# Will this change to a Trainium2 kernel pass its check?

The kernel runs 3 model parts in a row (switch, bloom560, glmedge) on the 8 cores of one Trainium2 chip. It is written with Tile and Bass and kept as a source tree under src/, which a build step joins into one file. The check builds it, runs it in the instruction-level simulator with the race detector on, and compares the outputs with a reference. The source before the change passes.

## The change

~~~diff
--- a/src/bloom560/outproj.py
+++ b/src/bloom560/outproj.py
@@ -17,8 +17,7 @@
     for lo, hi in HALVES:
         for r in range(8):
             last = nc.tensor.matmul(a.ps[:, lo:hi], a.got2[:, r, :], a.wo2[:, r, lo:hi], start=False, stop=r == 7, skip_group_check=True)
-            if r == 7 or not ticks:
-                ticks.append(k.pe(last))
+        ticks.append(k.pe(last))
     return ticks
 def norm(k, ticks):
     nc, a, pe, v, s, dve, act = k.nc, k.a, k.pe, k.nc.vector, k.nc.scalar, k.dve, k.act
--- a/src/bloom560/sections.py
+++ b/src/bloom560/sections.py
@@ -2,7 +2,8 @@
 from src.common.kernel import ACTF
 from src.common.norm import LN_EXP
 from src.common.order import finished, section
-from src.common.warm import after, touch, warm
+from src.common.stream import rest
+from src.common.warm import touch, warm
 from src.glmedge import front as glm_front
 from src.glmedge import load as glm_load
 from src.glmedge import mlp as glm_mlp
@@ -25,18 +26,18 @@
         pe="ps ident vrows wraw2 ba2 wext2 bx2 wqkv2 zall2_0 zall2_1 vt2 qa2 qb2 k2 p2 pt2 v2 nat2 zeros",
         act="ps zeros bias2 qa2 vt2 v2 s2 negm2 p2 pt2",
         dve="ps cols bias2 qb2 k2 alibi2 negm2 s2 pt2 rec2 nat2 mix2",
-        pool="strip3 zall2_1 seen",
+        pool="strip3",
     ):
         glm_front.constants(k)
         touch(k, pe="wqkv2", act="qa2 vt2 v2 p2", dve="k2 qb2 s2 mix2")
         biases = prepare.biases(k)
         warm(k, 3, 9)
-        after(k, k.nc.sync, "zall2_1")
-        load.load_up(k, (3, 4, 5, 6))
+        rest(k, "z2t")
+        load.load_up(k, (6,))
         k.dve.wait(k.nc.sync, biases)
         load.load_up(k, (2, 7))
         load.load_row_biases(k)
-        load.load_down(k, range(3))
+        load.load_down(k, range(5))
         attention.attention(k, biases)
 def feed(k):
     nc = k.nc
@@ -48,11 +49,11 @@
     ):
         gain = glm_load.load_gain(k)
         touch(k, pe="wo2 wu2_0 wu2_3 wu2_6 wu2_2 wu2_7 wd2_0 wd2_1", act="hid2", dve="z3 h3t")
+        rest(k, "mix2")
+        late = load.load_down(k, range(5, 8))
         outproj.begin(k)
         warm(k, 2, 7)
-        arrived, *ticks = outproj.project(k)
-        k.pe.wait(nc.sync, arrived)
-        late = load.load_down(k, range(3, 8))
+        ticks = outproj.project(k)
         k.pe.wait(nc.sync, ticks[1])
         loaded = glm_load.load_gate_up(k) | {"g": gain}
         ready = outproj.norm(k, ticks)
--- a/src/common/constants.py
+++ b/src/common/constants.py
@@ -14,7 +14,6 @@
     ("ones", [128], BF),
     ("zeros", [512], BF),
     ("same16", [16], BF),
-    ("seen", [2], BF),
     ("side", [4], F32),
     ("sides", [2], F32),
 )
--- a/src/common/exchange.py
+++ b/src/common/exchange.py
@@ -26,22 +26,21 @@
             cc.wait_entry_barrier(synchronizes=[])
             masks = [get_cc_xor_peer_info(arm.logical ^ r, r, node_id_4=arm.node_id_4).peer_dma_mask for r in range(1, 8)]
             cc.wait_inc(cc.sems[0], sum(mask.bit_count() for mask in masks), acquire=[every])
-def rows_to_rank0(k, tile, every, out):
-    sync, n = k.nc.sync, tile.shape[1]
-    through_hbm = every is None
-    every = k.nc.dram_tensor(f"{tile.display_name}_all", [8, 128, n], BF) if through_hbm else every
-    rows = out[:, :].rearrange("(b r j) f -> b j r f", b=4, r=8)
-    own = lambda: sync.dma_start(out=rows[:, :, 0, :], in_=tile[:])
-    if through_hbm:
-        own()
-    def store(blocks):
-        if 0 in blocks and not through_hbm:
-            own()
+class Rows:
+    def __init__(self, k, tile, every, out):
+        self.k, self.tile, self.through_hbm = k, tile, every is None
+        self.every = k.nc.dram_tensor(f"{tile.name}_all", [8, 128, tile.shape[1]], BF) if self.through_hbm else every
+        self.rows = out[:, :].rearrange("(b r j) f -> b j r f", b=4, r=8)
+    def own(self):
+        self.k.nc.sync.dma_start(out=self.rows[:, :, 0, :], in_=self.tile[:])
+    def send(self):
+        every, hbm = self.every, self.through_hbm
+        to_rank0(self.k, self.tile[:], every[:, :, :], (lambda rank: every[rank, :, :]) if hbm else (lambda rank: every[:, rank, :]))
+    def store(self, blocks):
         for b in blocks:
-            part = every[1:, 32 * b : 32 * b + 32, :].rearrange("r j f -> j r f") if through_hbm else every[32 * b : 32 * b + 32, 1:, :]
-            sync.dma_start(out=rows[b, :, 1:, :], in_=part)
-    to_rank0(k, tile[:], every[:, :, :], (lambda rank: every[rank, :, :]) if through_hbm else (lambda rank: every[:, rank, :]))
-    return store
+            rows = slice(32 * b, 32 * b + 32)
+            part = self.every[1:, rows, :].rearrange("r j f -> j r f") if self.through_hbm else self.every[rows, 1:, :]
+            self.k.nc.sync.dma_start(out=self.rows[b, :, 1:, :], in_=part)
 def blocks_to_rank0(k, tile, every, out):
     k.nc.sync.dma_start(out=out[0:16, :], in_=tile[0:16, :])
     to_rank0(k, tile[0:16, :], every[:, :], lambda rank: every[16 * rank : 16 * rank + 16, :])
--- a/src/common/stream.py
+++ b/src/common/stream.py
@@ -19,4 +19,6 @@
 def landed(engine, *tickets):
     for sem, count in tickets:
         engine.wait_ge(sem, count)
+def rest(k, name):
+    k.stream.load(getattr(k.a, name), k.a.first_column(name)[0:1, :], k.ins["bloom560_b_o"][0:1].unsqueeze(0))
 
--- a/src/common/warm.py
+++ b/src/common/warm.py
@@ -12,7 +12,4 @@
             last = eng.activation(column(name), k.a.zeros[:, 0:1], ACTF.Copy) if eng is nc.scalar else eng.memset(column(name), 0.0)
         if names:
             c.wait(eng, c(last))
-def after(k, engine, name):
-    g = k.nc.gpsimd
-    k.pool.wait(engine, k.pool(g.tensor_copy(k.a.seen[0:1, 0:1], k.a.first_column(name)[0:1, :])))
 
--- a/src/glmedge/sections.py
+++ b/src/glmedge/sections.py
@@ -9,7 +9,7 @@
         dve="ps gate3 hid3 part3",
     ):
         k.nc.scalar.preload_act_table_set("silu_and_others")
-        touch(k, pe="w3g wd3 own3 y1b", act="x4 gate3 part3")
+        touch(k, pe="w3g own3 y1b", act="x4 gate3 part3")
         mlp.residual(k)
         warm(k, 3, 11)
         turned = mlp.turn(k)
--- a/src/schedule.py
+++ b/src/schedule.py
@@ -1,11 +1,12 @@
 from src.bloom560 import sections as bloom
-from src.common.exchange import blocks_to_rank0, exchange, on_rank0, rows_to_rank0
+from src.common.exchange import Rows, blocks_to_rank0, exchange, on_rank0
 from src.glmedge import sections as glm
 from src.switch import sections as switch
 from src.switch.fallback import fallback, read_flag
 HEADS, ROWS = "R p S t -> S p R t", "R (S j) a f -> S (R j) a f"
 def run(k):
     a = k.a
+    y0, y1 = Rows(k, a.y0b, None, k.outs[0]), Rows(k, a.y1b, a.y1all, k.outs[1])
     with k.tc.manual_schedule():
         switch.attend(k)
         exchange(k, [(a.got1[:], a.mix1[:])], rearrange=HEADS)
@@ -19,15 +20,16 @@
         halves = enumerate((a.zall2_0, a.zall2_1))
         exchange(k, [(out[:].rearrange("p r k t -> p r (k t)"), a.z2t[:, c, :, :].rearrange("p k t -> p (k t)")) for c, out in halves], repeat="R p f -> S p R f")
         bloom.attend(k)
+        y0.own()
         exchange(k, [(a.got2[:], a.mix2[:])], rearrange=HEADS)
-        store_y0 = rows_to_rank0(k, a.y0b, None, k.outs[0])
+        y0.send()
         bloom.feed(k)
         exchange(k, [(a.x4n[:], a.z4[1:32:2, :])], repeat="R j f -> S (R j) f")
-        store_y1 = rows_to_rank0(k, a.y1b, a.y1all, k.outs[1])
+        y1.send()
         glm.feed(k)
-        on_rank0(k, lambda: (store_y0(range(4)), store_y1(range(2))))
+        on_rank0(k, lambda: (y0.store(range(4)), y1.own(), y1.store(range(2))))
         exchange(k, [(a.parts3[:], a.part3[:])], rearrange="R (S j) f -> S (R j) f", sizes=dict(j=16))
         glm.finish(k)
-        on_rank0(k, lambda: store_y1(range(2, 4)))
+        on_rank0(k, lambda: y1.store(range(2, 4)))
         blocks_to_rank0(k, a.y2b, a.y2all, k.outs[2])
 
--- a/src/switch/sections.py
+++ b/src/switch/sections.py
@@ -3,7 +3,7 @@
 from src.common import columns, constants
 from src.common.norm import LN_EXP
 from src.common.order import finished, section
-from src.common.stream import landed
+from src.common.stream import landed, rest
 from src.common.warm import touch, warm
 from src.switch import attention, experts, front, load, outproj, qkv, route
 def attend(k):
@@ -99,6 +99,8 @@
         constants.build_rows(k)
         k.dve(k.nc.vector.tensor_copy(a.gm1f[:], a.gm1[:]))
         outproj.begin(k)
+        rest(k, "mix1")
+        bloom_load.load_up(k, (0, 1))
         touch(k, pe="wo1", act="sent", dve="h1", bank=6)
         ticks = outproj.project(k)
         outproj.select(k, ticks)
@@ -117,13 +119,12 @@
         touch(k, pe="compact", act="hc relu1", dve="hid1")
         warm(k, 5, 2)
         tail = k.pool(nc.gpsimd.memset(a.hid1[:, :, experts.SLOTS :], 0.0))
-        arrived = k.pe.n + 1
+        rest(k, "sent")
+        got_down = load.load_expert(k, "down")
+        bloom_load.load_out_projection(k)
+        bloom_load.load_up(k, (3, 4, 5))
         ready = experts.compaction(k)
         warm(k, 5, 3)
-        k.pe.wait(nc.sync, arrived)
-        got_down = load.load_expert(k, "down")
-        bloom_load.load_out_projection(k)
-        bloom_load.load_up(k, (0, 1))
         aside = prepare.alongside(k)
         hid = experts.gate_up(k, ready, aside)
         for _ in aside:
~~~

## Review

The diff adds rest() in src/common/stream.py, with loads into mix1, z2t, mix2 and sent, and removes one after() call and two waits of Sync on a PE count. Which lines define k.stream.load, first_column, touch, warm and the section helpers?

~~~text
$ grep -rnE 'first_column|def |class |display_name' src/common
src/common/norm.py:3:def rstd(nc, out, var, eps):
src/common/norm.py:6:def mean_square(nc, engine, junk, x, n, out):
src/common/norm.py:12:def ln_stats(nc, stats, mv, chunks, eps):
src/common/warm.py:2:def warm(k, bank, n):
src/common/warm.py:6:def touch(k, pe="", act="", dve="", bank=7):
src/common/warm.py:7:    nc, column = k.nc, k.a.first_column
src/common/warm.py:15:def after(k, engine, name):
src/common/warm.py:17:    k.pool.wait(engine, k.pool(g.tensor_copy(k.a.seen[0:1, 0:1], k.a.first_column(name)[0:1, :])))
src/common/arena.py:9:def nbytes(free, dtype):
src/common/arena.py:14:class Arena:
src/common/arena.py:15:    def __init__(self, tc, *plans):
src/common/arena.py:26:    def first_column(self, name):
src/common/arena.py:31:    def bank(self, b, n=1, dtype=F32):
src/common/arena.py:34:def stack(base, *items, end=BYTES):
src/common/stream.py:2:class Stream:
src/common/stream.py:3:    def __init__(self, tc):
src/common/stream.py:7:    def reset(self):
src/common/stream.py:9:    def load(self, tensor, out, in_):
src/common/stream.py:19:def landed(engine, *tickets):
src/common/order.py:2:class Counter:
src/common/order.py:3:    def __init__(self, tc, name, engine):
src/common/order.py:6:    def __call__(self, ins, by=1):
src/common/order.py:10:    def wait(self, engine, tick):
src/common/order.py:14:    def reset(self):
src/common/order.py:16:def finished(k, counter, *names):
src/common/order.py:19:def section(k, name, **uses):
src/common/constants.py:22:def build(k):
src/common/constants.py:24:    def ramp(tile, fill, compare, pattern, base=0, step=1):
src/common/constants.py:47:def sides(k, early):
src/common/constants.py:50:def build_rows(k):
src/common/columns.py:7:def direct(k, tile, name, n, first=0, rows=128):
src/common/columns.py:10:def load_turned(k):
src/common/columns.py:13:def turn(k, out):
src/common/columns.py:15:def turned(a, name, i=0):
src/common/exchange.py:5:def exchange(k, parts, **pattern):
src/common/exchange.py:12:def on_rank0(k, work):
src/common/exchange.py:16:def to_rank0(k, part, every, place):
src/common/exchange.py:29:def rows_to_rank0(k, tile, every, out):
src/common/exchange.py:32:    every = k.nc.dram_tensor(f"{tile.display_name}_all", [8, 128, n], BF) if through_hbm else every
src/common/exchange.py:37:    def store(blocks):
(57 lines in all)
~~~

The grep placed first_column at src/common/arena.py:26, stack at line 34 and Stream.load at src/common/stream.py:9. How does the arena place tiles, and what does first_column return?

~~~text
$ cat -n src/common/arena.py | sed -n '1,60p'
1	from concourse import mybir
2	BF, F32, I32 = mybir.dt.bfloat16, mybir.dt.float32, mybir.dt.int32
3	SIZE = {BF: 2, F32: 4, I32: 4}
4	BYTES = 210_944
5	W0 = 0
6	WD2, WU2, WO2, WQ2 = 0, 65_536, 131_072, 147_456
7	A0 = 158_208
8	C0 = 206_848
9	def nbytes(free, dtype):
10	    n = SIZE[dtype]
11	    for x in free:
12	        n *= x
13	    return n
14	class Arena:
15	    def __init__(self, tc, *plans):
16	        nc = tc.nc
17	        nc.alloc_sbuf_tensor("arena", [128, BYTES], mybir.dt.uint8)
18	        base = nc.sbuf_base - BYTES
19	        self.plan = {}
20	        for plan in plans:
21	            for name, (offset, free, dtype) in plan.items():
22	                assert name not in self.plan and offset % 32 == 0 and offset + nbytes(free, dtype) <= BYTES, name
23	                self.plan[name] = (offset, free, dtype)
24	                setattr(self, name, nc.alloc_sbuf_tensor_at(name, [128, *free], dtype, offset=base + offset))
25	        self.ps = nc.alloc_psum_tensor("ps", [128, 4096], F32)
26	    def first_column(self, name):
27	        column = getattr(self, name)[:]
28	        while len(column.shape) > 2:
29	            column = column[:, 0]
30	        return column[:, 0:1]
31	    def bank(self, b, n=1, dtype=F32):
32	        view = self.ps[:, 512 * b : 512 * (b + n)]
33	        return view if dtype == F32 else view.bitcast(dtype)
34	def stack(base, *items, end=BYTES):
35	    plan, at = {}, base
36	    for name, free, dtype in items:
37	        plan[name] = (at, free, dtype)
38	        at += -(-nbytes(free, dtype) // 32) * 32
39	    assert at <= end, (items[-1][0], at, end)
40	    return plan
~~~

What is the full body of Stream in src/common/stream.py?

~~~text
$ grep -rnE . src/common/stream.py
1:RING = 16
2:class Stream:
3:    def __init__(self, tc):
4:        self.queue = tc.nc.sync
5:        self.ring = [tc.alloc_semaphore(f"load{i}") for i in range(RING)]
6:        self.next, self.counts, self.done = 0, [0] * RING, {}
7:    def reset(self):
8:        self.counts, self.done = [0] * RING, {}
9:    def load(self, tensor, out, in_):
10:        i = self.next
11:        self.next = (i + 1) % RING
12:        sem = self.ring[i]
13:        if self.counts[i]:
14:            self.queue.wait_ge(sem, self.counts[i])
15:        self.queue.dma_start(out=out, in_=in_).then_inc(sem, 16)
16:        self.counts[i] += 16
17:        self.done.setdefault((sem, self.counts[i]), []).append(tensor[:])
18:        return sem, self.counts[i]
19:def landed(engine, *tickets):
20:    for sem, count in tickets:
21:        engine.wait_ge(sem, count)
~~~

Counter and section are defined at src/common/order.py:2 and 19 in the first grep. What does a section name for each engine, and what does it make the tiles wait for?

~~~text
$ grep -rnE . src/common/order.py
1:from contextlib import contextmanager
2:class Counter:
3:    def __init__(self, tc, name, engine):
4:        self.sem, self.engine, self.n = tc.alloc_semaphore(name), engine, 0
5:        self.seen = {}
6:    def __call__(self, ins, by=1):
7:        ins.then_inc(self.sem, by)
8:        self.n += by
9:        return self.n
10:    def wait(self, engine, tick):
11:        if tick > self.seen.get(engine, 0):
12:            engine.wait_ge(self.sem, tick)
13:            self.seen[engine] = tick
14:    def reset(self):
15:        self.n, self.seen = 0, {}
16:def finished(k, counter, *names):
17:    k.early.setdefault((counter.sem, counter.n), []).extend(getattr(k.a, x)[:] for x in names)
18:@contextmanager
19:def section(k, name, **uses):
20:    counters = dict(pe=k.pe, act=k.act, dve=k.dve, pool=k.pool)
21:    for c in counters.values():
22:        c.reset()
23:    k.stream.reset()
24:    k.early, done = {}, {}
25:    with k.tc.tile_critical(name=name, done=done):
26:        yield
27:        for which, names in uses.items():
28:            c = counters[which]
29:            assert c.n, (name, which)
30:            done.setdefault((c.sem, c.n), []).extend(getattr(k.a, x)[:] for x in names.split())
31:        for key, tensors in (*k.early.items(), *k.stream.done.items()):
32:            done.setdefault(key, []).extend(tensors)
~~~

arena.py:24 gives each tile a fixed offset from its plan, and order.py:25-32 shows each section is a tile_critical whose done list releases tiles by the counter; stream.py:17 adds each load's tile. The diff moves loads of wo2, wu2 and wd2 weights. At which offsets do the plans place those tiles, mix1, sent, z2t, mix2, y0b, y1b and wd3?

~~~text
$ grep -rnE 'W0|A0|C0|WD2|WU2|WO2|WQ2|\("|stack|^    "|\d_\{|_\{' src
src/main.py:8:PAIRS, ALL = ("core_a", "core_b"), ("core_a", "core_b", "hbm")
src/main.py:26:def tile_stack_switch_bloom560_glmedge_kernel(tc, ins, outs):
src/NAME:1:stack_switch_bloom560_glmedge
src/bloom560/sections.py:45:        pe="ps zeros ones brow2 ident y0b got2 wo2 z3 h3t hid2 y1b " + " ".join(f"wd2_{i}" for i in range(8)),
src/bloom560/sections.py:62:        finished(k, k.pe, *(f"wu2_{i}" for i in range(8)))
src/bloom560/mlp.py:16:                w = getattr(a, f"wu2_{t}")
src/bloom560/mlp.py:32:            w = getattr(a, f"wd2_{m // 4}")
src/bloom560/front.py:23:        out = a.z2t[:, :, 3 * i : 3 * i + 3, :].rearrange("p c k j -> p k c j")
src/bloom560/front.py:24:        counter(copy(out, zt.rearrange("p (k c j) -> p k c j", k=3, c=2)))
src/bloom560/plan.py:1:from src.common.arena import A0, BF, F32, W0, WD2, WO2, WQ2, WU2, stack
src/bloom560/plan.py:3:    **{f"wd2_{c}": (WD2 + 8192 * c, [4, 1024], BF) for c in range(8)},
src/bloom560/plan.py:4:    **{f"wu2_{c}": (WU2 + 8192 * c, [4096], BF) for c in range(8)},
src/bloom560/plan.py:5:    **stack(WO2, ("wo2", [8, 1024], BF)),
src/bloom560/plan.py:6:    **stack(WQ2, ("wraw2", [3, 6, 128], BF), ("wqkv2", [6, 3, 128], BF), end=A0),
src/bloom560/plan.py:7:    **stack(WU2 + 16_384, ("wext2", [3, 6, 128], BF), end=WU2 + 21_504),
src/bloom560/plan.py:8:    **stack(W0 + 40_960, ("s2", [2, 1024], F32), ("p2", [2, 1024], BF), ("pt2", [2, 1024], BF), end=W0 + 57_344),
src/bloom560/plan.py:9:    **stack(W0 + 57_344, ("alibi2", [2, 1024], F32), end=WU2),
src/bloom560/plan.py:10:    **stack(
src/bloom560/plan.py:11:        A0,
src/bloom560/plan.py:12:        ("y0b", [768], BF), ("z2", [768], BF), ("z2t", [2, 6, 64], BF), ("qa2", [1024], BF), ("qb2", [1024], BF), ("k2", [1024], BF),
src/bloom560/plan.py:13:        ("vt2", [1024], BF), ("v2", [8, 2, 65], BF), ("nat2", [4, 64], BF), end=A0 + 22_016,
src/bloom560/plan.py:15:    **stack(A0 + 22_016, ("zall2_0", [8, 6, 64], BF), ("zall2_1", [8, 6, 64], BF), ("mix2", [8, 128], BF), ("got2", [8, 128], BF)),
src/bloom560/plan.py:16:    **stack(A0 + 22_016, ("hid2", [32, 128], BF), ("h3t", [8, 128], BF), ("z3", [1024], BF)),
src/bloom560/plan.py:17:    **stack(A0 + 38_944, ("y1b", [1024], BF), ("brow2", [2, 1024], BF), end=A0 + 45_088),
src/bloom560/plan.py:18:    **stack(
src/bloom560/plan.py:19:        A0 + 47_136,
src/bloom560/plan.py:20:        ("slope2", [2], BF), ("ga2", [6], BF), ("ba2", [6], BF), ("gx2", [6], BF), ("bx2", [6], BF), ("ga2f", [6], F32), ("gx2f", [6], F32),
src/bloom560/plan.py:21:        ("gm2", [8], BF), ("bm2", [8], BF), ("gm2f", [8], F32), ("bm2f", [8], F32), ("negm2", [16], F32), ("rec2", [8], F32), ("bias2", [4], F32), ("st2", [4, 6], F32), ("mv2", [2], F32), ("shift2", [1], F32), end=A0 + 48_160,
src/bloom560/attention.py:34:        return out.rearrange("p s (b j) -> p b s j", b=2), turned.rearrange("p (b s j) -> p b s j", b=2, s=8)
src/bloom560/load.py:6:    for i, name in enumerate("qkv"):
src/bloom560/load.py:7:        w = ins[f"bloom560_w_{name}"]
src/bloom560/load.py:8:        st.load(a.wraw2, a.wraw2[:, i, :, :], w[0:768, :].rearrange("(p k) c -> p k c", p=128))
src/bloom560/load.py:9:        st.load(a.wext2, a.wext2[0:42, i, :, :], w[768:1020, :].rearrange("(p k) c -> p k c", p=42))
src/bloom560/load.py:10:        st.load(a.wext2, a.wext2[42:43, i, 0:4, :], w[1020:1024, :].rearrange("(p k) c -> p k c", p=1))
src/bloom560/load.py:13:        st.load(ext, ext[42:43, 0:4], ins[name][1020:1024].rearrange("(p k) -> p k", p=1))
src/bloom560/load.py:22:    w = k.ins["bloom560_w_o"][:, :].rearrange("(k p) c -> p k c", p=128)
src/bloom560/load.py:26:    w = k.ins["bloom560_w_up"][:, :].rearrange("(p k) f -> p k f", p=128)
src/bloom560/load.py:28:        tile = getattr(k.a, f"wu2_{c}")
src/bloom560/load.py:31:    w = k.ins["bloom560_w_down"][:, :].rearrange("(c k p) f -> c p k f", p=128, k=4)
src/bloom560/load.py:32:    tiles = {c: getattr(k.a, f"wd2_{c}") for c in chunks}
(169 lines in all)
~~~

The grep showed wd2_c at 8192*c, wu2_c at 65536+8192*c, and s2, p2, pt2, alibi2 at 40960 to 65536 under wd2_5 to wd2_7, wext2 under wu2_2; the list was cut before the other plans. Which tiles do src/switch/plan.py and its offsets place under wu2_0, wu2_1, wu2_3 to wu2_5, wd2_3 and wd2_4?

~~~text
$ grep -rnE . src/switch/plan.py
1:from src.common.arena import A0, BF, F32, I32, WD2, WU2, stack
2:from src.switch.config import SLOTS
3:E0 = WD2
4:N0 = WU2 + 37_376
5:PLAN = {
6:    **stack(E0, ("w_e_gate", [6, 1536], BF), ("w_e_up", [6, 1536], BF), ("w_e_down", [12, 768], BF), end=WU2),
7:    **stack(N0, ("w_raw", [3, 6, 192], BF)),
8:    **stack(N0 + 11_520, ("wo1", [8, 768], BF), end=WU2 + 65_536),
9:    **stack(WU2 + 28_672, ("xo", [768], BF)),
10:    **stack(WU2 + 30_720, ("bias_a", [1920], BF), ("bias_b", [1408], BF), end=N0),
11:    **stack(A0, ("x1all", [8, 768], BF), ("h1t", [6, 1024], BF)),
12:    **stack(A0, ("s1", [2, 1024], F32), ("p1", [2, 1024], BF), ("nat1", [4, 64], BF)),
13:    **stack(WU2 + 24_576, ("pt1", [2, 1024], BF)),
14:    **stack(A0 + 24_576, ("qa1", [1024], BF), ("k1", [1024], BF), ("v1", [8, 2, 65], BF), ("qb1", [512], BF), ("mix1", [8, 128], BF), ("got1", [8, 128], BF)),
15:    **stack(
16:        A0 + 35_872,
17:        ("sel", [2, 128], BF), ("comb", [2, 128], BF), ("compact", [2, 256], BF), ("expand", [2, 2, 128], BF),
18:        ("sent_in", [2, 768], BF), ("back_in", [2, 768], BF),
19:    ),
20:    **stack(WU2 + 21_504, ("junk_v", [768], BF), ("junk_s", [768], BF)),
21:    **stack(
22:        A0,
23:        ("h1", [768], BF), ("sent", [2, 768], BF), ("hc", [6, SLOTS], BF), ("hid1", [12, 192], BF), ("eo", [2, 768], BF),
24:        ("back", [2, 768], BF), ("relu1", [2, SLOTS], F32), end=A0 + 22_016,
25:    ),
26:    **stack(
27:        A0 + 48_160,
28:        ("r1", [8], F32), ("negm1", [12], F32), ("rec1", [4], F32), ("rr", [8], F32), ("rhl", [2], BF), end=A0 + 48_640,
29:    ),
30:}
31:FALLBACK = stack(
32:    A0 + 18_912,
33:    ("fh", [768], BF), ("ft", [6, 128], BF), ("facc", [768], F32), ("fw", [2, 6, 128], BF), ("fd", [768], BF), ("frelu", [128], F32),
34:    ("fhid", [128], BF), ("fgate", [1], F32), ("fterm", [2, 768], BF), end=A0 + 35_872,
35:)
36:ROUTE = stack(
37:    WU2 + 61_184,
38:    ("count", [256], F32),
39:    ("pos16", [2, 16], F32),
40:    ("row16", [2], F32),
(44 lines in all)
~~~

The plan places junk_v and junk_s at WU2+21504 (wu2_2), pt1 at WU2+24576, xo at +28672, bias_a at +30720, w_raw at +37376 to 44288, wo1 at +48896 to 61184, and w_e_down at 36864 to 55296. Wu2_3 to wu2_5 span WU2+24576 to 49152, so wo1's first 256 bytes lie in wu2_5. In the switch sections, which are the last accesses of xo, bias_a, bias_b, pt1, w_raw and wo1?

~~~text
$ cat -n src/switch/sections.py | sed -n '72,148p'
72	        keys = [qkv.keys(k, 0, first_k, on_act=True)]
73	        for b in range(3):
74	            x.out(1, b)
75	        landed(nc.tensor, got_w[qkv.V])
76	        qkv.project_v(k, 0, x, range(2))
77	        second_k = qkv.project(k, qkv.K, 1, x)
78	        qkv.project_v(k, 0, x, range(2, 3))
79	        k.dve.wait(nc.scalar, sides)
80	        queries = qkv.queries(k, 0, first_q, on_act=True)
81	        keys.append(qkv.keys(k, 1, second_k, on_act=False))
82	        for ticket in got_b:
83	            nc.vector.wait_ge(*ticket)
84	        k.pool.wait(nc.vector, zeros)
85	        k.pool.wait(nc.tensor, late)
86	        attention.Attention(k, x, keys, queries, ones).run()
87	        warm(k, 0, 4)
88	def dispatch(k):
89	    a = k.a
90	    with section(
91	        k, "switch_dispatch",
92	        pe="ps ident selg compact xo got1 wo1 sel h1 rhl zeros below mown mexp ones mall blocks nrowb",
93	        act="ps zeros junk_s rr",
94	        dve="ps gown gownf mown rank sel pos16 selg gall mall mine mexp nrow nrowb cnt ncmax row16 same16 counti gm1 gm1f val compact count comb expand h1 rr rhl",
95	    ):
96	        route.sender(k)
97	        route.counts(k)
98	        finished(k, k.dve, "flag")
99	        constants.build_rows(k)
100	        k.dve(k.nc.vector.tensor_copy(a.gm1f[:], a.gm1[:]))
101	        outproj.begin(k)
102	        touch(k, pe="wo1", act="sent", dve="h1", bank=6)
103	        ticks = outproj.project(k)
104	        outproj.select(k, ticks)
105	        finished(k, k.act, "sent")
106	        finished(k, k.dve, "sent")
107	        route.turn(k, route.receiver(k))
108	def expert(k):
109	    nc, a = k.nc, k.a
110	    with section(
111	        k, "switch_experts",
112	        pe="ps sent_in compact hc w_e_gate w_e_up hid1 w_e_down expand eo zeros",
113	        act="ps zeros gm1f hc relu1 eo back wraw2 ga2f wqkv2",
114	        dve="ps gm1f hc relu1 hid1 eo back alibi2 slope2 ga2 gx2 gm2 bm2 ga2f gx2f gm2f bm2f wqkv2 wext2",
115	        pool="hid1 alibi2",
116	    ):
117	        touch(k, pe="compact", act="hc relu1", dve="hid1")
118	        warm(k, 5, 2)
119	        tail = k.pool(nc.gpsimd.memset(a.hid1[:, :, experts.SLOTS :], 0.0))
120	        arrived = k.pe.n + 1
121	        ready = experts.compaction(k)
122	        warm(k, 5, 3)
123	        k.pe.wait(nc.sync, arrived)
124	        got_down = load.load_expert(k, "down")
125	        bloom_load.load_out_projection(k)
126	        bloom_load.load_up(k, (0, 1))
127	        aside = prepare.alongside(k)
128	        hid = experts.gate_up(k, ready, aside)
129	        for _ in aside:
130	            pass
131	        experts.expand(k, hid, experts.down(k, hid, tail, got_down))
~~~

The diff puts rest(mix1) and load_up(0, 1) into dispatch before project, and the loads of w_e_down and wu2_3 to wu2_5 behind rest(sent) in expert. Lines 72-131, the source before the change, did not show where xo, bias_a and w_raw are last read. Glmedge tiles share the arena (the diff drops wd3 from touch). Where does src/glmedge/plan.py put them?

~~~text
$ cat -n src/glmedge/plan.py | sed -n '1,40p'
1	from src.common.arena import A0, BF, F32, WO2, WU2, stack
2	PLAN = {
3	    **stack(WO2, ("w3g", [2, 8, 768], BF), ("w3u", [2, 8, 768], BF), end=A0 + 22_016),
4	    **stack(WU2, ("wd3", [6, 2048], BF)),
5	    **stack(A0 + 22_016, ("part3", [2048], BF), ("parts3", [2048], BF)),
6	    **stack(A0 + 22_016, ("z4", [1024], BF)),
7	    **stack(WU2 + 24_576, ("y2all", [2048], BF), ("y1all", [8, 1024], BF), ("y2b", [2048], BF)),
8	    **stack(A0 + 30_208, ("hid3", [6, 128], BF), ("gate3", [768], F32), ("x4", [8, 128], BF), ("junk3", [512], BF), end=A0 + 38_400),
9	    **stack(A0 + 45_088, ("x4n", [1024], BF)),
10	    **stack(
11	        A0 + 38_400,
12	        ("own3", [128], BF), ("r3", [2], F32), ("g3", [2, 8], BF), ("g3f", [2, 8], F32),
13	        end=A0 + 38_944,
14	    ),
15	    **stack(A0 + 48_160, ("strip3", [240], BF)),
16	}
~~~

The glmedge plan puts w3u at 155648 to 180224, over y0b and z2t; gate3 at A0+31744 to 34816 covers mix2's first byte at A0+34304; wd3 lies over wu2_0 to wu2_2. Hazards: each rest() write has no named waiter before a later tile takes its bytes; a rest target may be read afterwards; and wu2_3 to wu2_5 may overtake reads of xo, bias_a, w_raw and wo1. Which lines of src/ use mix1, sent, z2t, mix2, xo, bias_a, w_raw, wo1 or wd3?

~~~text
$ grep -rnE 'a\.(mix1|sent|z2t|mix2|xo|bias_[ab]|w_raw|wo1|wd3|pt1|z2)\b|k\.a, "|wd3\b.*touch|def fallback' src
src/bloom560/front.py:17:    dve.wait(nc.tensor, dve(v.tensor_scalar(a.z2[:], a.y0b[:], a.mv2[:, 0:1], a.mv2[:, 1:2], op0=ALU.subtract, op1=ALU.mult)))
src/bloom560/front.py:21:            last = nc.tensor.transpose(zt[:, 128 * t : 128 * t + 128], a.z2[:, 3 * i + t :: KIN], a.ident[:])
src/bloom560/front.py:23:        out = a.z2t[:, :, 3 * i : 3 * i + 3, :].rearrange("p c k j -> p k c j")
src/bloom560/attention.py:33:        out = self.k.a.mix2[64 * (g % 2) : 64 * (g % 2) + 64, :, 64 * (g // 2) : 64 * (g // 2) + 64]
src/switch/fallback.py:43:def fallback(k, flag):
src/switch/sections.py:21:        zeros = k.pool(nc.gpsimd.memset(a.mix1[:], 0.0))
src/switch/outproj.py:9:        k.nc.tensor.matmul(k.a.ps[:, lo:hi], k.a.ident[:], k.a.xo[:, lo:hi], start=True, stop=False)
src/switch/outproj.py:15:            last = nc.tensor.matmul(a.ps[:, lo:hi], a.got1[:, r, :], a.wo1[:, r, lo:hi], start=False, stop=r == 7)
src/switch/outproj.py:52:        c(s.activation(a.sent[:, h, :], rows, ACTF.Copy, scale=scale) if eng is s else v.tensor_scalar_mul(a.sent[:, h, :], rows, scale))
src/switch/attention.py:11:        self.s, self.p, self.pt, self.nat, self.negm, self.rec, self.back = a.s1, a.p1, a.pt1, a.nat1, a.negm1, a.rec1, a.flip
src/switch/attention.py:42:        table, at = (self.k.a.bias_b, 128 * (3 - tile)) if head else (self.k.a.bias_a, 128 * (7 - tile))
src/switch/attention.py:47:        mix = self.k.a.mix1
src/switch/load.py:7:        st.load(a.bias_a, a.bias_a[:], src(pb, k.half_sp * (2 * 2047), (1, 128), (1, 1920))),
src/switch/load.py:8:        st.load(a.bias_b, a.bias_b[:], src(pb, 2047 + 512 - k.half_sp * 512, (1, 128), (1, 1408))),
src/switch/load.py:11:    w, wo1 = k.ins["switch_w_o"][:, :].rearrange("(g h p) c -> h p g c", h=3, p=64), k.a.wo1
src/switch/load.py:16:    k.stream.load(k.a.xo, k.a.xo[:], src(k.ins["switch_x"], k.pid_sp * (32 * D), (256 * D, 4), (D, 32), (1, D)))
src/switch/qkv.py:12:    return {m: k.stream.load(a.w_raw, a.w_raw[:, m, :, :], ins[f"switch_w_{'qkv'[m]}"][:, :].rearrange("(p k) c -> p k c", p=128)) for m in names}
src/switch/qkv.py:14:    return k.a.w_raw[:, m, t, bass.ds(k.half_t * 64, 128)]
src/schedule.py:11:        exchange(k, [(a.got1[:], a.mix1[:])], rearrange=HEADS)
src/schedule.py:13:        exchange(k, [(a.sent_in[:], a.sent[:])], rearrange=ROWS, sizes=dict(j=16))
src/schedule.py:20:        exchange(k, [(out[:].rearrange("p r k t -> p r (k t)"), a.z2t[:, c, :, :].rearrange("p k t -> p (k t)")) for c, out in halves], repeat="R p f -> S p R f")
src/schedule.py:22:        exchange(k, [(a.got2[:], a.mix2[:])], rearrange=HEADS)
src/glmedge/mlp.py:59:            last = nc.tensor.matmul(a.bank(BANKS[n]), a.hid3[:, m, :], a.wd3[:, m, 512 * n : 512 * n + 512], start=False, stop=m == FT - 1)
src/glmedge/load.py:13:        k.stream.load(k.a.wd3, k.a.wd3[:, i : i + 2, :], w[:, i : i + 2, :])
~~~

The lines show each rest() target read by its exchange, and wo1 and xo read at src/switch/outproj.py:9-15, before sent at line 52; mix1 is also cleared at sections.py:21. They did not show a wait for a rest() write. Does Tile track tiles by byte range or by name, and what does tile_critical wait for at its start and end?

~~~text
$ grep -rnE 'tile_critical|overlapping|overlaps|byte range|first (access|use|touch)|alloc_sbuf_tensor_at' docs
(library or docs, not printed)
~~~

docs/trainium-docs/programming-models/02-tile.md treats tensors that alloc_sbuf_tensor_at placed on shared bytes under different names as aliases; it orders their accesses in ordinary code and at the borders of a section's body. At which access does a section wait, and is an aliased access inside a body ordered by Tile?

~~~text
$ cat -n docs/trainium-docs/programming-models/02-tile.md | sed -n '116,176p'
(library or docs, not printed)
~~~

The page says that, with done=, Tile holds each body instruction back until previous work on its own tensors is over, that aliases are ordered at body edges, and that the kernel orders the instructions of one body against each other. Open: how mlp reads late for chunks 5 to 7, whether pool still counts in bloom attend, whether seen is used elsewhere, and which section loads wd3.

~~~text
$ grep -rnE '\blate\b|\.seen\b|strip3|k\.pool\(|load_down|load_gate_up|loaded|return .*st\.load|return .*stream\.load|return \{|tiles\[|\.name\b|display_name' src
src/main.py:10:    return {
src/bloom560/sections.py:28:        pool="strip3 zall2_1 seen",
src/bloom560/sections.py:39:        load.load_down(k, range(3))
src/bloom560/sections.py:55:        late = load.load_down(k, range(3, 8))
src/bloom560/sections.py:57:        loaded = glm_load.load_gate_up(k) | {"g": gain}
src/bloom560/sections.py:64:        glm_load.load_down(k)
src/bloom560/sections.py:66:        glm_mlp.fold(k, loaded, "gate", range(8))
src/bloom560/sections.py:67:        done = mlp.down(k, gelu, late)
src/bloom560/sections.py:70:        finished(k, k.dve, *"ps st2 mv2 shift2 z3 h3t gm2f bm2f junk3 r3 strip3 w3g z4".split())
src/bloom560/sections.py:71:        glm_mlp.fold(k, loaded, "up", range(8))
src/bloom560/mlp.py:23:def down(k, ticks, late):
src/bloom560/mlp.py:30:            if lo == 0 and m % 4 == 0 and m // 4 in late:
src/bloom560/mlp.py:31:                nc.tensor.wait_ge(*late[m // 4])
src/bloom560/prepare.py:10:    return k.pool(g.memset(a.wext2[:, :, 4:6, :], 0.0))
src/bloom560/load.py:30:def load_down(k, chunks):
src/bloom560/load.py:33:    return {c: k.stream.load(tile, tile[:], w[c, :, :, :]) for c, tile in tiles.items()}
src/switch/sections.py:19:        ident, filled, late = constants.build(k)
src/switch/sections.py:20:        ones = k.pool(nc.gpsimd.memset(a.v1[:, :, :, 64:65], 1.0))
src/switch/sections.py:21:        zeros = k.pool(nc.gpsimd.memset(a.mix1[:], 0.0))
src/switch/sections.py:85:        k.pool.wait(nc.tensor, late)
src/switch/sections.py:119:        tail = k.pool(nc.gpsimd.memset(a.hid1[:, :, experts.SLOTS :], 0.0))
src/switch/load.py:22:    return [k.stream.load(tile, tile[:, n * i : n * i + n, :], w[:, n * i : n * i + n, :]) for i in range(3)]
src/switch/qkv.py:12:    return {m: k.stream.load(a.w_raw, a.w_raw[:, m, :, :], ins[f"switch_w_{'qkv'[m]}"][:, :].rearrange("(p k) c -> p k c", p=128)) for m in names}
src/common/warm.py:17:    k.pool.wait(engine, k.pool(g.tensor_copy(k.a.seen[0:1, 0:1], k.a.first_column(name)[0:1, :])))
src/common/order.py:5:        self.seen = {}
src/common/order.py:11:        if tick > self.seen.get(engine, 0):
src/common/order.py:13:            self.seen[engine] = tick
src/common/order.py:15:        self.n, self.seen = 0, {}
src/common/constants.py:45:    late = pool(g.iota(a.counti[:, 0:1], pattern=[[0, 1]], base=0, channel_multiplier=1))
src/common/constants.py:46:    return ident, early, late
src/common/columns.py:9:    return k.stream.load(tile, tile[0:rows, 0:n], vec[first : first + rows * n].rearrange("(p c) -> p c", c=n))
src/common/columns.py:12:    return [k.stream.load(rows, rows[AT[name] : AT[name] + n, :], k.ins[name][:].rearrange("(c p) -> c p", p=128)) for name, n in TURNED]
src/common/exchange.py:18:    with tc.collective(replica_groups=CORES, shared_outs=[every], sems=1, stream=part.tensor.name) as cc:
src/common/exchange.py:32:    every = k.nc.dram_tensor(f"{tile.display_name}_all", [8, 128, n], BF) if through_hbm else every
src/build.py:29:            out.add(n.name)
src/build.py:31:            out |= {(a.asname or a.name).split(".")[0] for a in n.names}
src/build.py:37:            if isinstance(n, (ast.ExceptHandler, ast.MatchAs, ast.MatchStar)) and n.name:
src/build.py:38:                out.add(n.name)
src/build.py:45:        self.name, self.text = name, path_of(name).read_text()
src/build.py:51:            ours = ours or isinstance(n, ast.Import) and any(a.name.split(".")[0] == "src" for a in n.names)
(70 lines in all)
~~~

The last lines show late as a dictionary keyed by chunk, tested with m // 4 in late at mlp.py:30, and wd3's load called in feed at sections.py:64; they did not show the strip3 counter, the bodies of touch and exchange, or tile.name.

## Verdict

1. The change starts weight loads earlier. The waits on PE counts and on zall2_1 give way to rest(), a Sync load into an exchange source. 2. With done=, Tile orders at section edges the aliases that alloc_sbuf_tensor_at placed on shared bytes under different names, and holds a body instruction back until previous work on its own tensors is over (02-tile.md:153-154). 3. wu2_3 to wu2_5 cover xo, bias_a, bias_b, w_raw and the first bytes of wo1; those belong to earlier sections, and xo and wo1 are read at outproj.py:9-15. Tile orders them. 4. wd2_3 and wd2_4 end at 5*8192=40960, where s2 begins (bloom560/plan.py:8), so the attend body does not collide. wd2_5 to wd2_7 cover s2, p2, pt2 and alibi2, and are loaded one section later. 5. The grep showed no later reader of mix1, sent, z2t or mix2 than the exchange of each. stream.py:17 lists each rest() write, so gate3 over mix2 and w3u over z2t, in later sections, wait. 6. late is keyed by chunk (load.py:33, mlp.py:30), so chunks 5 to 7 keep their wait and Tile orders 3 and 4. 7. wd3 is loaded in feed and read in the next section, so PE likely waits at mlp.py:59. 8. Weightiest and open: whether the exchange marks its source as read before rest() overwrites it, whether strip3 alone raises the pool count in attend, and tile.name. Each likely holds; no wait cycle was found.

Forecast: passes.

## The check

~~~text
tile_stack_switch_bloom560_glmedge.py: 40 modules, 1619 lines
Relative error of output 0 in the simulator: 4.361e-03
Relative error of output 1 in the simulator: 7.084e-03
Relative error of output 2 in the simulator: 8.276e-03
1 passed
~~~

## What the pass rests on

The changed kernel passed with output errors of 4.361e-03, 7.084e-03 and 8.276e-03. In bloom attend the chunk range ends at wd2_4, one byte short of s2 at 40960. How do the attend and feed lines now split the wd2 loads?

~~~text
$ cat -n src/bloom560/sections.py | sed -n '20,75p'
20	        front.norm(k, *combine.combine(k))
21	        finished(k, k.dve, "z2t", "ps")
22	        prepare.pad(k)
23	def attend(k):
24	    with section(
25	        k, "bloom_attention",
26	        pe="ps ident vrows wraw2 ba2 wext2 bx2 wqkv2 zall2_0 zall2_1 vt2 qa2 qb2 k2 p2 pt2 v2 nat2 zeros",
27	        act="ps zeros bias2 qa2 vt2 v2 s2 negm2 p2 pt2",
28	        dve="ps cols bias2 qb2 k2 alibi2 negm2 s2 pt2 rec2 nat2 mix2",
29	        pool="strip3",
30	    ):
31	        glm_front.constants(k)
32	        touch(k, pe="wqkv2", act="qa2 vt2 v2 p2", dve="k2 qb2 s2 mix2")
33	        biases = prepare.biases(k)
34	        warm(k, 3, 9)
35	        rest(k, "z2t")
36	        load.load_up(k, (6,))
37	        k.dve.wait(k.nc.sync, biases)
38	        load.load_up(k, (2, 7))
39	        load.load_row_biases(k)
40	        load.load_down(k, range(5))
41	        attention.attention(k, biases)
42	def feed(k):
43	    nc = k.nc
44	    with section(
45	        k, "bloom_mlp",
46	        pe="ps zeros ones brow2 ident y0b got2 wo2 z3 h3t hid2 y1b " + " ".join(f"wd2_{i}" for i in range(8)),
47	        act="ps zeros mv2 shift2 z3 h3t gm2f bm2f hid2 cols r3",
48	        dve="g3 g3f w3u",
49	    ):
50	        gain = glm_load.load_gain(k)
51	        touch(k, pe="wo2 wu2_0 wu2_3 wu2_6 wu2_2 wu2_7 wd2_0 wd2_1", act="hid2", dve="z3 h3t")
52	        rest(k, "mix2")
53	        late = load.load_down(k, range(5, 8))
54	        outproj.begin(k)
55	        warm(k, 2, 7)
56	        ticks = outproj.project(k)
57	        k.pe.wait(nc.sync, ticks[1])
58	        loaded = glm_load.load_gate_up(k) | {"g": gain}
59	        ready = outproj.norm(k, ticks)
60	        glm_front.own_rows(k)
61	        finished(k, k.dve, "own3")
62	        gelu = mlp.up(k, ready)
63	        finished(k, k.pe, *(f"wu2_{i}" for i in range(8)))
64	        k.pe.wait(nc.sync, k.pe.n)
65	        glm_load.load_down(k)
66	        nc.scalar.preload_act_table_set(LN_EXP)
67	        glm_mlp.fold(k, loaded, "gate", range(8))
68	        done = mlp.down(k, gelu, late)
69	        warm(k, 3, 10)
70	        glm_front.scale(k, *glm_front.round_rows(k, done))
71	        finished(k, k.dve, *"ps st2 mv2 shift2 z3 h3t gm2f bm2f junk3 r3 strip3 w3g z4".split())
72	        glm_mlp.fold(k, loaded, "up", range(8))
~~~

The plan puts s2 at 40960, the first byte of wd2_5, so the attend body's use of s2 matters. How does the attention code use s2, and does Sync wait on it?

~~~text
$ cat -n src/bloom560/attention.py | sed -n '1,70p'
1	from src.bloom560.qkv import K, Q, TURNED, V, Projection
2	from src.common.softmax import WIDE, Units
3	class Attention(Units):
4	    units = [(h, i, 128 * i + 128) for c in range(2) for h in range(2) for i in range(4 * c, 4 * c + 4)]
5	    on_dve = (1, 3, 5, 7, 9, 11, 13)
6	    columns = WIDE
7	    def __init__(self, k, projections):
8	        super().__init__(k)
9	        a, self.projections = k.a, projections
10	        self.key, self.v = a.k2, a.v2
11	        self.s, self.p, self.pt, self.nat, self.negm, self.rec, self.back = a.s2, a.p2, a.pt2, a.nat2, a.negm2, a.rec2, a.ident
12	    def wait_for(self, c, *what):
13	        for m in what:
14	            for counter, tick in self.projections[c].ticks[m]:
15	                counter.wait(self.k.nc.tensor, tick)
16	    def score(self, u):
17	        if u % 8 == 0:
18	            self.wait_for(u // 8, Q, K)
19	        if u == 8:
20	            self.wait_for(1, V, TURNED)
21	        super().score(u)
22	    def mix(self, u):
23	        if u % 8 == 0:
24	            self.wait_for(u // 8, TURNED)
25	        super().mix(u)
26	    def q(self, head, tile):
27	        return (self.k.a.qb2 if head else self.k.a.qa2)[:, 128 * tile : 128 * tile + 128]
28	    def bias(self, head, tile, n):
29	        return self.k.a.alibi2[:, head, 1024 - n : 1024]
30	    def weights(self, p, j):
31	        return p[:, 128 * j : 128 * j + 128]
32	    def sent(self, g, turned):
33	        out = self.k.a.mix2[64 * (g % 2) : 64 * (g % 2) + 64, :, 64 * (g // 2) : 64 * (g // 2) + 64]
34	        return out.rearrange("p s (b j) -> p b s j", b=2), turned.rearrange("p (b s j) -> p b s j", b=2, s=8)
35	def attention(k, biases):
36	    k.dve.wait(k.nc.scalar, biases)
37	    k.dve.wait(k.nc.vector, biases)
38	    one, two = Projection(k, 0, (0, 1, 5, 7)), Projection(k, 1, (3, 1, 1, 3))
39	    one.project(K)
40	    one.project(Q)
41	    one.project(V)
42	    Attention(k, (one, two)).run({
43	        1: one.turn, 3: lambda: two.project(K, one.ticks[K]), 4: lambda: two.project(Q),
44	        5: lambda: two.project(V, two.ticks[K]), 6: lambda: two.turn(two.ticks[Q]),
45	    })
~~~

Lines 36-41 place the wd2 loads of attend directly before attention, with wd2_5 to wd2_7 left to feed behind rest(mix2). attention.py:11 binds s2 as the score tile, and the body holds no wait of Sync on it. Does moving wd2_5 alone across that split make the check fail?

The choice of chunks guards the attention scratch. wd2_4 ends at byte 40960 and wd2_5 fills 40960 to 49152, exactly the bytes of s2 (bloom560/plan.py:3 and 8). In feed, wd2_5 comes in a later section, so Tile orders it behind the listed uses of s2. Loaded in attend, before attention at line 41, it lies in one body with s2, and Tile adds no waits between the instructions of a body; besides the ring semaphores of stream.py, the lines of attend make Sync wait only for biases. The DMA write and the score accesses to s2 by ACT and DVE are then unordered, so the race detector should stop the run.

~~~diff
--- a/src/bloom560/sections.py
+++ b/src/bloom560/sections.py
@@ -37,7 +37,7 @@
         k.dve.wait(k.nc.sync, biases)
         load.load_up(k, (2, 7))
         load.load_row_biases(k)
-        load.load_down(k, range(5))
+        load.load_down(k, range(6))
         attention.attention(k, biases)
 def feed(k):
     nc = k.nc
@@ -50,7 +50,7 @@
         gain = glm_load.load_gain(k)
         touch(k, pe="wo2 wu2_0 wu2_3 wu2_6 wu2_2 wu2_7 wd2_0 wd2_1", act="hid2", dve="z3 h3t")
         rest(k, "mix2")
-        late = load.load_down(k, range(5, 8))
+        late = load.load_down(k, range(6, 8))
         outproj.begin(k)
         warm(k, 2, 7)
         ticks = outproj.project(k)
~~~

Data race: the build should pass, and the simulator should report a RaceCondition in bloom attention between the Sync DMA write of wd2_5 and an ACT or DVE access to s2 on the same bytes.

~~~text
tile_stack_switch_bloom560_glmedge.py: 40 modules, 1619 lines
E   concourse.bass_interp.WorkerRaceCondition: Worker process crashed during simulation: 1 (exit code 1), 2 (exit code 1), 3 (exit code 1), 4 (exit code 1), 5 (exit code 1), 6 (exit code 1), 7 (exit code 1), 8 (exit code 1)
E   Worker 1 raised bass_rust.RaceCondition: Single-core race (core 0)
E   WRITE(timed_kernel/s2_197) without proper synchronization with prior op WRITE(timed_kernel/wd2_5_182) that updates load8 to 80, but this WRITE only waited on load8 >= 48. The prior op is SDMA packets on HWDGE queue of SP (qSPDynamicHW) engines 0,1,2,3,4,5,6,7,8,9,10,11,12,13,14,15 (#72 on engine 0).
E   Prior Instruction I-2051 :  SP DMACopy wait:S[load8]>=64 out=[dt.bfloat16@timed_kernel/wd2_5_182_set:[[4096, 128], [1024, 4], [1, 1024]]] in=[dt.bfloat16@bloom560_w_down_set+2621440:[[1024, 128], [131072, 4], [1, 1024]]] queue=qSPDynamicHW mode=Copy oob_is_err=True cce_op=AluOpType.bypass single_packet=False ant_dge_precooked=True  update:S[load8]+=16 layer=timed_kernel
E   Current Instruction I-2085 : DVE TENSOR_TENSOR_REDUCE_ADD_MIN wait:S[pe]>=94 out=[dt.float32@timed_kernel/s2_197_set:[[2048, 128], [1, 128]], dt.float32@timed_kernel/negm2_230_set:[[16, 128], [1, 1]]] in=[dt.float32@ps_set:[[4096, 128], [1, 128]], dt.float32@timed_kernel/alibi2_200_set+896:[[2048, 128], [1, 128]], 300000000000000000000000000000000000000, -1] isa_opcode=174 verify=True op_name=TENSOR_TENSOR_REDUCE_ADD_MIN rd1_en=True subdim=0 shape=CustomDveShape.TTSS imm2=0.0 row=2 perf_max=0 stateful=False  layer=timed_kernel
E   Prior WRITE AP: PhysicalAccessPattern(ap=[[4096, 128], [1024, 4], [1, 1024]], offset=0, dtype=dt.bfloat16, dynamic_ap_info=None, memref='timed_kernel/wd2_5_182', memsetref='timed_kernel/wd2_5_182_set', shape_register=None, bass_ap=None)
E   Current WRITE AP: PhysicalAccessPattern(ap=[[2048, 128], [1, 128]], offset=0, dtype=dt.float32, dynamic_ap_info=None, memref='timed_kernel/s2_197', memsetref='timed_kernel/s2_197_set', shape_register=None, bass_ap=None)
E   Shadow view of prior WRITE:1018
E   Shadow view of current WRITE:1072
E   Prior Instruction Traceback:
E     File "test_sim_stack_switch_bloom560_glmedge.py", line 1161, in test_tile_stack_switch_bloom560_glmedge
E       _rtest()
E     File "test_sim_stack_switch_bloom560_glmedge.py", line 867, in test_tile_stack_switch_bloom560_glmedge
E       _ret = tile_stack_switch_bloom560_glmedge_kernel(tc, ins, outs)
E     File "src/main.py:29, in tile_stack_switch_bloom560_glmedge_kernel
E       schedule__run(k)
E     File "src/schedule.py:22, in schedule__run
E       bloom560_sections__attend(k)
E     File "src/bloom560/sections.py:40, in bloom560_sections__attend
E       bloom560_load__load_down(k, range(6))
E     File "src/bloom560/load.py:33, in bloom560_load__load_down
E       return {c: k.stream.load(tile, tile[:], w[c, :, :, :]) for c, tile in tiles.items()}
E     File "src/common/stream.py:15, in load
E       self.queue.dma_start(out=out, in_=in_).then_inc(sem, 16)
E   Current Instruction Traceback:
E     File "test_sim_stack_switch_bloom560_glmedge.py", line 1161, in test_tile_stack_switch_bloom560_glmedge
E       _rtest()
E     File "test_sim_stack_switch_bloom560_glmedge.py", line 867, in test_tile_stack_switch_bloom560_glmedge
E       _ret = tile_stack_switch_bloom560_glmedge_kernel(tc, ins, outs)
E     File "src/main.py:29, in tile_stack_switch_bloom560_glmedge_kernel
E       schedule__run(k)
E     File "src/schedule.py:22, in schedule__run
E       bloom560_sections__attend(k)
E     File "src/bloom560/sections.py:41, in bloom560_sections__attend
E       bloom560_attention__attention(k, biases)
E     File "src/bloom560/attention.py:42, in bloom560_attention__attention
E       bloom560_attention__Attention(k, (one, two)).run({
E     File "src/common/softmax.py:79, in run
E       self.maximum(step)
E     File "src/common/softmax.py:24, in maximum
...
E     File "concourse/bass.py", line 1227, in custom_op
E   caused by RuntimeError: in instruction I-2085: OpDebugInfo(OpDebugInfoData { op_name: None, tensorizer_id: None, filename: Some("tile_stack_switch_bloom560_glmedge.py"), lineno: Some(381), bass_funcname: Some("common_softmax__Units.maximum"), kernel_name: Some("test_tile_stack_switch_bloom560_glmedge:timed_kernel"), 
E   (The other workers' errors are in this exception's `raised`, and on stderr.)
1 failed
~~~

## Why

In src/bloom560/sections.py the changed attend loads wd2_0 to wd2_4 on the Sync queue, and feed loads wd2_5 to wd2_7. By src/bloom560/plan.py, wd2_4 ends just before byte 40960, where s2 and wd2_5 both begin. This split passed. With wd2_5 moved into attend, the run ended in a RaceCondition: a DVE write to s2 had waited on load8 only to 48, while the wd2_5 DMA raises it to 80. Per 02-tile.md, Tile adds no waits between the instructions of one tile_critical body. The runs isolate this split alone; they do not show what orders wd2_5 in feed, nor whether the rest() loads are needed. In these runs, attend held with wd2 chunks that end before the first byte of s2, and raced once it also loaded the chunk over s2 without a sufficient wait before the s2 write.

Read before the verdict: src/common/arena.py:1-60, src/switch/sections.py:72-148, src/glmedge/plan.py:1-40, docs/trainium-docs/programming-models/02-tile.md:116-176.
